# Will this change to a Trainium2 kernel pass its check?

The kernel runs 3 model parts in a row (vith, stable3, phimoe) on the 8 cores of one Trainium2 chip. It is written with Tile and Bass and kept as a source tree under src/, which a build step joins into one file. The check builds it, runs it in the instruction-level simulator with the race detector on, and compares the outputs with a reference. The source before the change passes.

## The change

~~~diff
--- a/src/common/sems.py
+++ b/src/common/sems.py
@@ -13,7 +13,7 @@
     "xo",
     "r_mix", "r_h20", "r_h20b", "r_h21", "r_h22",
     "r_in0", "r_in1", "r_in2", "r_in3", "r_in2b", "r_in3b", "r_m", "r_m2",
-    "r_n1", "r_n2", "r_h", "r_res",
+    "r_n1", "r_n2", "r_h", "r_h1", "r_res",
     "r_y00", "r_y01", "r_y02", "r_y10", "r_y11", "r_y12", "r_y20", "r_y21",
     "t_mix", "t_h20", "t_h2", "t_n", "t_h", "t_y", "t_cr",
     "t_p0", "t_p1", "t_p2", "t_q0", "t_q1", "t_m",
--- a/src/common/stream.py
+++ b/src/common/stream.py
@@ -2,7 +2,7 @@
 from src.stable3 import plan as stable3
 from src.vith import plan as vith
 ORDER = vith.FIRST + vith.SECOND + stable3.SMALL + phimoe.EARLY + vith.W_O + stable3.EARLY + vith.THIRD
-ORDER += phimoe.FIRST + phimoe.MIDDLE + stable3.LATE + phimoe.MIDDLE_B + phimoe.LATE_A0 + phimoe.LATE_B + phimoe.LATE_A1
+ORDER += phimoe.FIRST + phimoe.MIDDLE + stable3.LATE + phimoe.MIDDLE_B + phimoe.LATE_B + phimoe.LATE_A0 + phimoe.LATE_A1
 N = {name: n for n, name in enumerate(ORDER)}
 def load(k, name, dst, src, window=16, eng=None, **how):
     n, eng = N[name], eng or k.sp
--- a/src/phimoe/experts.py
+++ b/src/phimoe/experts.py
@@ -54,14 +54,15 @@
         lo = c * 1024 + u * 512
         yield slot[:, u, :], T.back2[:, i * 128 : i * 128 + 128], T.yx2[:, lo : lo + 512], True, True
 def landed(k, eng, last):
-    for n in range(N[last] - 7, N[last] + 1):
+    for n in range(N[last] - 11, N[last] + 1):
         eng.wait_ge(k.s.ld[n % 16], 16 * (n // 16 + 1))
 def ring(k, q, a, d):
     s = k.s
     return ((k.act, s.a_free, s.a_full, a, k.pa[a % 2]), (k.dve, s.d_free, s.d_full, d, k.pd[d % 2]))[q % 2]
 def gather(k, a, d):
-    s, n = k.s, N["hall"]
-    k.pe.wait_ge(s.ld[n % 16], 16 * (n // 16 + 1))
+    s = k.s
+    for n in (N["hall0"], N["hall1"]):
+        k.pe.wait_ge(s.ld[n % 16], 16 * (n // 16 + 1))
     for q in range(4):
         eng, free, full, n, slot = ring(k, q, a, d)
         k.pe.wait_ge(free, max(n - 1, 0))
--- a/src/phimoe/load.py
+++ b/src/phimoe/load.py
@@ -44,8 +44,9 @@
 def late(k, after_a):
     t, w = k.t, k.ins["phimoe_w_down"]
     k.sp.wait_ge(k.s.a_full, after_a)
-    k.sp.wait_ge(k.s.r_h, PAIR_GAIN)
-    load(k, "hall", t.hall[:], k.hall[:, :, :], window=8)
+    for i, arrived in enumerate((k.s.r_h, k.s.r_h1)):
+        k.sp.wait_ge(arrived, PAIR_GAIN)
+        load(k, f"hall{i}", t.hall[:, i], k.hall[:, i, :], window=8)
     for h in range(2):
         cols = slice(h * 1024, h * 1024 + 1024)
         load(k, f"dn02{h}", t.w_dn_a1[:, 0, cols], w[0, 256:384, cols], window=8)
--- a/src/phimoe/norm.py
+++ b/src/phimoe/norm.py
@@ -1,15 +1,16 @@
 from src.common import norm
 from src.common.exchange import SENT, push
 from src.phimoe.config import ROWS
+def part(k, n, after_a, quarters):
+    k.dve.wait_ge(k.s.a_free, after_a)
+    return norm.part(k, n, k.t.y1[ROWS, :2048], ROWS, 2048, quarters)
 def root(k, n, after_a):
-    for c in range(4):
-        k.dve.wait_ge(k.s.a_free, after_a[c // 2])
-        last = norm.part(k, n, k.t.y1[ROWS, :2048], ROWS, 2048, [c])
-    norm.root(k, n, ROWS, last)
+    norm.root(k, n, ROWS, part(k, n, after_a, range(2, 4)))
 def send(k, n):
     for sem in (k.s.t_p1, k.s.t_p2):
         k.dve.wait_ge(sem, 2 * SENT)
     norm.center(k, n, k.t.y1[ROWS, :2048], ROWS, k.t.h[ROWS, :])
     k.pool.wait_ge(k.s.n_xn, n + 1)
-    push(k, k.hall[:, :, :], k.t.h[ROWS, :], k.s.r_h, k.s.t_h, repeat="R (i p) n -> S (R p) i n", sizes={"i": 2})
+    for i, recv in enumerate((k.s.r_h, k.s.r_h1)):
+        push(k, k.hall[:, i, :], k.t.h[32 + 16 * i : 48 + 16 * i, :], recv, k.s.t_h, repeat="R p n -> S (R p) n")
 
--- a/src/phimoe/plan.py
+++ b/src/phimoe/plan.py
@@ -32,7 +32,7 @@
     "yx": (16384, (128, 2048), BF, 8, 9),
     "backs": (50944, (128, 8, 256), BF, 8, 9),
     "inbox4": (200576, (128, 2, 8, 128), BF, 8, 9),
-    "res": (198528, (128, 2, 256), BF, 7, 9),
+    "res": (177152, (128, 2, 256), BF, 7, 9),
     "y2": (199552, (128, 2, 2, 128), BF, 8, 9),
     "part4": (133120, (128, 2, 2048), BF, 8, 9),
     "yx2": (141312, (128, 2048), BF, 8, 9),
@@ -45,5 +45,5 @@
 MIDDLE_B = [f"up{x}{i}" for i in range(PIECES // 2 - 1, PIECES) for x in range(2)]
 LATE_A0 = ["dn00", "dn01"]
 LATE_B = [f"dn1{j}" for j in range(3)]
-LATE_A1 = ["hall", "dn020", "dn021", "dn03", "dn13"]
+LATE_A1 = ["hall0", "hall1", "dn020", "dn021", "dn03", "dn13"]
 
--- a/src/schedule.py
+++ b/src/schedule.py
@@ -8,7 +8,7 @@
 def settle(k):
     s, pool = k.s, k.pool
     vith_sends = (s.t_mix, 2), (s.t_h20, 1), (s.t_h2, 3), (s.t_n, 2), (s.t_p0, 2), (s.t_p1, 2), (s.t_p2, 2)
-    other_sends = (s.t_q0, 4), (s.t_q1, 4), (s.t_h, 1), (s.t_m, 2), (s.t_y, 10), (s.t_cr, 3), (s.hello, 1)
+    other_sends = (s.t_q0, 4), (s.t_q1, 4), (s.t_h, 2), (s.t_m, 2), (s.t_y, 10), (s.t_cr, 3), (s.hello, 1)
     for sem, n in vith_sends + other_sends:
         pool.wait_ge(sem, SENT * n)
 def store(k, out, src):
--- a/src/stable3/order.py
+++ b/src/stable3/order.py
@@ -7,11 +7,11 @@
 from src.stable3 import attend, finish, out_proj, qkv
 from src.vith import finish as vith_finish
 from src.vith import order as vith_order
-def chunk(k, i, c, a, d, held):
-    if c % 2 == 0:
-        return out_proj.project(k, i, c, a, held), d
-    d = out_proj.project(k, i, c, d, held)
-    out_proj.send(k, i, c // 2, a, d)
+def chunk(k, i, c, a, d, held, ring):
+    n = out_proj.project(k, i, c, (a, d)[ring], held, ring)
+    a, d = (a, n) if ring else (n, d)
+    if c % 2:
+        out_proj.send(k, i, c // 2, a, d)
     return a, d
 def scores(k, i, a, d, cols):
     for b in range(2):
@@ -25,49 +25,45 @@
     u = t + 1
     def also(place, a, d):
         return extra[place](a, d) if place in extra else (a, d)
-    a = qkv.project(k, "qk", t, a)
-    rows = a
-    a = qkv.project(k, "v", t, a)
+    a = rows = qkv.project(k, "qk", t, a)
     qkv.rotate(k, t, rows)
-    d = also("v", a, d)[1]
+    d = qkv.project(k, "v", t, d, by=k.dve)
+    a, d = also("v", a, d)
     qkv.project(k, "qk", u, a + 1, range(5))
     cols = qkv.columns(k, t, a)
     if t == 0:
         warm.table(k, FN.Exp)
     a = rows = qkv.project(k, "qk", u, a + 1, range(5, 10))
     a, d = also("qk", a, d)
+    qkv.rotate(k, u, rows)
     d = scored = scores(k, t, a, d, cols)
     a, d = also("scores", a, d)
-    qkv.project(k, "v", u, a, range(6))
-    qkv.rotate(k, u, rows)
-    d = lifted = attend.lift_tile(k, t, d, scored)
-    a = qkv.project(k, "v", u, a, range(6, 10))
+    a = qkv.project(k, "v", u, a)
     if t == 2:
         phimoe_load.late(k, a)
+    a = cols = qkv.columns(k, u, a)
+    d = lifted = attend.lift_tile(k, t, d, scored)
     a = weighed = weights(k, t, a, lifted)
-    a = cols = qkv.columns(k, u, a)
     a, d = also("weights", a, d)
+    d = attend.row_max(k, u, 0, d, cols)
+    a, d = also("maxima", a, d)
+    d = scored = attend.row_max(k, u, 1, d, cols)
     d = mixed = attend.values(k, t, d, weighed)
-    a, d = also("values", a, d)
-    d = attend.row_max(k, u, 0, d, cols)
+    d = lifted = attend.lift_tile(k, u, d, scored)
     a = flipped = out_proj.flip_mix(k, t, a, mixed)
-    d = scored = attend.row_max(k, u, 1, d, cols)
-    a, d = also("mix", a, d)
-    a, d = chunk(k, t, 0, a, d, flipped)
-    d = lifted = attend.lift_tile(k, u, d, scored)
     if t == 0:
         k.act.wait_ge(k.s.t_p0, 2 * SENT)
-    a, d = chunk(k, t, 1, a, d, flipped)
     a = weighed = weights(k, u, a, lifted)
-    a, d = chunk(k, t, 2, a, d, flipped)
+    for c, ring in enumerate((1, 0, 1)):
+        a, d = chunk(k, t, c, a, d, flipped, ring)
     d = mixed = attend.values(k, u, d, weighed)
-    a, d = chunk(k, t, 3, a, d, flipped)
+    a, d = chunk(k, t, 3, a, d, flipped, 0)
     a = flipped = out_proj.flip_mix(k, u, a, mixed)
     a, d = also("last", a, d)
     for c in range(4):
-        a, d = chunk(k, u, c, a, d, flipped)
-        if t == 0 and c == 0:
-            qkv.order_tokens(k, 1)
+        a, d = chunk(k, u, c, a, d, flipped, c % 2)
+    if t == 0:
+        qkv.order_tokens(k, 1)
     return a, d
 def first(k, a, d, y0):
     def second_rows(a, d):
@@ -79,9 +75,9 @@
     def third_rows(a, d):
         return a, vith_order.fold(k, 2, d)
     phimoe_load.middle_b(k)
-    a, d = pair(k, 0, a, d, v=second_rows, values=second_columns, last=third_rows)
+    a, d = pair(k, 0, a, d, v=second_rows, scores=second_columns, last=third_rows)
+    phimoe_load.late_b(k, d)
     phimoe_load.late_a0(k)
-    phimoe_load.late_b(k, d)
     vith_finish.send_rows(k, y0, (2, 0), d)
     return a, d
 def second(k, a, d, y1):
@@ -89,16 +85,18 @@
     def fold(a, d):
         a = finish.fold_rows(k, len(rows), a)
         rows.append(a)
-        if len(rows) == 2:
+        if len(rows) == 1:
+            phimoe_norm.part(k, 9, a, range(2))
+        else:
             finish.give_credit(k, a)
             phimoe_finish.send_input(k, a)
             finish.send_rows(k, y1, a)
         return a, d
     def norm(a, d):
-        phimoe_norm.root(k, 9, rows)
+        phimoe_norm.root(k, 9, rows[1])
         return a, d
     def send(a, d):
         phimoe_norm.send(k, 9)
         return a, d
-    return pair(k, 2, a, d, qk=fold, scores=fold, weights=norm, values=send)
+    return pair(k, 2, a, d, v=fold, qk=fold, weights=norm, maxima=send)
 
--- a/src/stable3/out_proj.py
+++ b/src/stable3/out_proj.py
@@ -12,9 +12,9 @@
     k.act.wait_ge(s.a_full, a + 1)
     k.act.copy(T.mT3[:, i % 2], out).then_inc(s.a_free, 1)
     return a + 1
-def project(k, i, c, n, after_a):
+def project(k, i, c, n, after_a, ring):
     s, T, pe = k.s, k.t, k.pe
-    eng, free, full, ps = ((k.act, s.a_free, s.a_full, k.pa), (k.dve, s.d_free, s.d_full, k.pd))[c % 2]
+    eng, free, full, ps = ((k.act, s.a_free, s.a_full, k.pa), (k.dve, s.d_free, s.d_full, k.pd))[ring]
     ps, sent = ps[n % 2], (s.t_q0, s.t_q1)[i % 2]
     if c == 0:
         pe.wait_ge(s.a_free, after_a)
@@ -39,8 +39,6 @@
 def send(k, i, h, after_a, after_d):
     s, T = k.s, k.t
     cols = slice(h * 1280, h * 1280 + 1280)
-    if i == 1 and h == 1:
-        k.pool.wait_ge(s.hn, 4)
     if i == 2 and h == 0:
         k.pool.wait_ge(s.cr2, GAIN)
     k.pool.wait_ge(s.a_free, after_a)
--- a/src/stable3/qkv.py
+++ b/src/stable3/qkv.py
@@ -23,13 +23,14 @@
     pool.memset(T.qk3[:, :, :HEADS, 80:82].bitcast(I32), 0)
     pool.memset(T.qk3[:, :, HEADS:, 80:82].bitcast(I32), ONE)
     pool.memset(T.qk3[:, :, :, 82:].bitcast(I32), 0).then_inc(k.s.cst_d, 1)
-def project(k, part, t, n, js=range(KT)):
-    s, T, pe, act = k.s, k.t, k.pe, k.act
-    slot, parts = k.pa[n % 2], {"qk": (0, 1), "v": (2,)}[part]
+def project(k, part, t, n, js=range(KT), by=None):
+    s, T, pe, act = k.s, k.t, k.pe, by or k.act
+    free, full, ring = (s.d_free, s.d_full, k.pd) if by else (s.a_free, s.a_full, k.pa)
+    slot, parts = ring[n % 2], {"qk": (0, 1), "v": (2,)}[part]
     if js[0] == 0:
         pe.wait_ge(s.hn, t + 1)
         pe.wait_ge(s.cb_d, 10)
-        pe.wait_ge(s.a_free, max(n - 1, 0))
+        pe.wait_ge(free, max(n - 1, 0))
     for j in js:
         tokens = T.hn[:, j, t * 128 : t * 128 + 128]
         for u, x in enumerate(parts):
@@ -38,12 +39,12 @@
         return n
     for u, x in enumerate(parts):
         op = pe.matmul(slot[:, u, :320], T.rows4[:], T.row3[:, :, x * 160 : x * 160 + 160], start=False, stop=True)
-    op.then_inc(s.a_full, 1)
+    op.then_inc(full, 1)
     act.wait_ge(s.cst_d, 3)
-    act.wait_ge(s.a_full, n + 1)
+    act.wait_ge(full, n + 1)
     heads = slot[:, : len(parts), :320].rearrange("p s (h e) -> p s h e", e=80)
     if part == "v":
-        act.copy(T.v3[:, t, :, :80], heads[:, 0]).then_inc(s.a_free, 1)
+        (act.tensor_copy if by else act.copy)(T.v3[:, t, :, :80], heads[:, 0]).then_inc(free, 1)
     else:
         act.wait_ge(s.rp, 2 * max(t - 1, 0))
         rot, rest = (x.rearrange("p (s h) e -> p s h e", s=2) for x in (T.rot[:, t % 2], T.qk3[:, t]))
~~~

## Review

The change splits the load of hall in two, reorders the stable3 pair, and moves the tile res. Which files make up src/, so that the files behind these changes can be opened?

~~~text
$ wc -l src/*
    1 src/NAME
  206 src/build.py
   28 src/common/arena.py
   54 src/common/consts.py
   32 src/common/exchange.py
    7 src/common/flip.py
   20 src/common/fold.py
   12 src/common/kernel.py
   25 src/common/norm.py
   28 src/common/sections.py
   21 src/common/sems.py
   38 src/common/softmax.py
   11 src/common/stream.py
    6 src/common/types.py
   12 src/common/warm.py
   13 src/main.py
    5 src/phimoe/config.py
  118 src/phimoe/experts.py
   31 src/phimoe/finish.py
   53 src/phimoe/further.py
   54 src/phimoe/load.py
   14 src/phimoe/norm.py
   27 src/phimoe/order.py
   48 src/phimoe/plan.py
   89 src/phimoe/route.py
   65 src/schedule.py
   39 src/stable3/attend.py
    1 src/stable3/config.py
   46 src/stable3/finish.py
   21 src/stable3/load.py
  103 src/stable3/order.py
   48 src/stable3/out_proj.py
   32 src/stable3/plan.py
   75 src/stable3/qkv.py
   35 src/stable3/weights.py
   35 src/vith/attend.py
    3 src/vith/config.py
   30 src/vith/embed.py
   43 src/vith/finish.py
   50 src/vith/load.py
   60 src/vith/mlp.py
   64 src/vith/norm2.py
  200 src/vith/order.py
   47 src/vith/out_proj.py
   43 src/vith/plan.py
   60 src/vith/prep.py
   32 src/vith/qkv.py
 2085 total
~~~

The listing shows src/phimoe/plan.py with 48 lines, which the change edits for the tile res and for LATE_A1. Which byte offset and which phases does each phimoe tile hold, and which of them lie near the new offset 177152 of res?

~~~text
$ cat -n src/phimoe/plan.py | sed -n '1,48p'
1	from concourse import mybir
2	from src.common.types import BF, F32
3	from src.phimoe.config import PIECES, SLOTS
4	TENSORS = {
5	    "gates": (8352, (128, 2, 2), BF, 0, 8),
6	    "gates_all": (8896, (128, 2, 16), BF, 0, 8),
7	    "chosen_all": (8960, (128, 2, 16), BF, 4, 8),
8	    "gates_f": (11808, (128, 4), F32, 4, 8),
9	    "chosen": (11840, (128, 4), F32, 4, 8),
10	    "chosen_b": (11872, (128, 4), BF, 4, 8),
11	    "count": (11904, (128, 1), mybir.dt.int32, 4, 8),
12	    "route": (11936, (128, 72), F32, 4, 8),
13	    "pick": (12224, (128, 2, 128), BF, 4, 8),
14	    "pick_g": (12736, (128, 2, 128), BF, 4, 8),
15	    "place_b": (13248, (128, 2, 16), BF, 4, 8),
16	    "slot": (13312, (128, 2), F32, 4, 9),
17	    "places": (14144, (16, 2, 128), BF, 4, 9),
18	    "w_gate0": (75776, (128, 16, 448), BF, 3, 8),
19	    "w_gate1": (90112, (128, 12, 448), BF, 3, 8),
20	    "w_gate1b": (100864, (128, 4, 448), BF, 4, 8),
21	    "w_upm": (104448, (128, 2, 16, 448), BF, 4, 8),
22	    "w_dn_b": (62720, (128, 3, 2048), BF, 7, 8),
23	    "w_dn_a0": (190336, (128, 2, 2048), BF, 7, 8),
24	    "w_dn_a1": (39936, (128, 2, 2048), BF, 8, 8),
25	    "h": (58624, (64, 2048), BF, 7, 7),
26	    "hall": (31744, (128, 2, 2048), BF, 8, 8),
27	    "seats": (186496, (16, 16, SLOTS), BF, 8, 9),
28	    "hid_rows": (4768, (128, 512), BF, 8, 8),
29	    "sg": (48128, (128, 448), F32, 8, 8),
30	    "hid4": (29696, (128, 4, 128), BF, 8, 8),
31	    "hxT": (25600, (128, 16, 128), BF, 8, 8),
32	    "yx": (16384, (128, 2048), BF, 8, 9),
33	    "backs": (50944, (128, 8, 256), BF, 8, 9),
34	    "inbox4": (200576, (128, 2, 8, 128), BF, 8, 9),
35	    "res": (198528, (128, 2, 256), BF, 7, 9),
36	    "y2": (199552, (128, 2, 2, 128), BF, 8, 9),
37	    "part4": (133120, (128, 2, 2048), BF, 8, 9),
38	    "yx2": (141312, (128, 2048), BF, 8, 9),
39	    "extra": (145408, (128, 2048), BF, 8, 9),
40	    "back2": (149504, (128, 256), BF, 8, 9),
41	}
42	EARLY = ["g_p", "b_p", "gates", "gates_all"]
43	FIRST = [f"gate0{i}" for i in range(PIECES)] + [f"gate1{i}" for i in range(PIECES - 2)]
44	MIDDLE = [f"gate1{i}" for i in range(PIECES - 2, PIECES)] + [f"up{x}{i}" for i in range(PIECES // 2 - 1) for x in range(2)]
45	MIDDLE_B = [f"up{x}{i}" for i in range(PIECES // 2 - 1, PIECES) for x in range(2)]
46	LATE_A0 = ["dn00", "dn01"]
47	LATE_B = [f"dn1{j}" for j in range(3)]
48	LATE_A1 = ["hall", "dn020", "dn021", "dn03", "dn13"]
~~~

res moves from 198528 to 177152 and has 1024 bytes, as (128, 2, 256) BF over phases 7 to 9, while w_dn_a0 starts at 190336. Which stable3 tiles lie in bytes 177152 to 178176, and in which phases?

~~~text
$ cat -n src/stable3/plan.py | sed -n '1,32p'
1	from src.common.types import BF, F32
2	TENSORS = {
3	    "row3": (9856, (128, 2, 480), BF, 2, 7),
4	    "bcol": (11776, (128, 20, 32), BF, 0, 2),
5	    "cs": (15616, (128, 4, 20), BF, 0, 7),
6	    "sn": (15776, (128, 4, 20), BF, 0, 7),
7	    "angles": (15936, (128, 2, 4, 10), BF, 0, 7),
8	    "raw3": (101376, (128, 3, 2, 10, 320), BF, 0, 3),
9	    "w3": (31744, (128, 10, 3, 320), BF, 2, 7),
10	    "tmp3": (195456, (128, 2, 960), F32, 2, 3),
11	    "alln": (190336, (128, 2, 8, 10, 32), BF, 4, 6),
12	    "hn": (200576, (128, 10, 512), BF, 4, 7),
13	    "w_o3": (16384, (128, 3, 2560), BF, 5, 7),
14	    "P3a0": (162816, (128, 2, 384), BF, 5, 7),
15	    "P3a1": (55040, (128, 2, 384), BF, 5, 7),
16	    "P3b0": (56576, (128, 2, 512), BF, 5, 7),
17	    "P3b1": (186496, (128, 2, 512), BF, 6, 7),
18	    "qkT3": (133120, (128, 8, 512), BF, 5, 7),
19	    "qk3": (141312, (128, 4, 8, 128), BF, 5, 7),
20	    "v3": (149504, (128, 4, 4, 81), BF, 5, 7),
21	    "part3": (152576, (128, 2, 2560), BF, 6, 7),
22	    "y1": (178816, (64, 2560), BF, 7, 9),
23	    "y1b": (20480, (128, 2, 2, 320), BF, 8, 9),
24	    "mix3": (4768, (128, 4, 384), BF, 4, 7),
25	    "inbox3": (165376, (128, 2, 2560), BF, 5, 9),
26	    "mT3": (175616, (128, 2, 3, 128), BF, 5, 7),
27	    "rot": (210816, (128, 2, 8, 20), F32, 5, 7),
28	    "turn": (2848, (128, 2, 8, 20), F32, 5, 7),
29	}
30	SMALL = ["g_s", "b_s", "cos", "sin"]
31	EARLY = ["q0", "q1", "k0", "k1", "v0", "v1"]
32	LATE = ["w_o30", "w_o31", "w_o32"]
~~~

In src/stable3/plan.py mT3 is (128, 2, 3, 128) BF, 1536 bytes from 175616, so it ends at 177152, and y1 begins at 178816; the new res ends at 178176, clear of both. Which vith tiles lie there?

~~~text
$ cat -n src/vith/plan.py | sed -n '1,43p'
1	from src.common.types import BF, F32
2	TENSORS = {
3	    "b_qkv": (2848, (1, 3, 160), BF, 0, 0),
4	    "row_qkv": (3808, (128, 3, 160), BF, 0, 0),
5	    "bcol_a": (4768, (128, 10, 32), BF, 0, 0),
6	    "hT": (16384, (128, 10, 768), BF, 0, 0),
7	    "xn": (31744, (128, 2, 1280), BF, 0, 0),
8	    "w_raw": (44544, (128, 3, 10, 160), BF, 0, 0),
9	    "w_qkv": (54144, (128, 3, 10, 160), BF, 0, 0),
10	    "xs": (190336, (128, 6, 1280), BF, 0, 0),
11	    "qk": (36864, (128, 6, 4, 128), BF, 0, 1),
12	    "v": (63744, (128, 6, 2, 81), BF, 0, 1),
13	    "qkT": (65696, (128, 4, 768), BF, 0, 1),
14	    "P": (16384, (128, 2, 6, 768), BF, 1, 1),
15	    "w_o": (75776, (128, 10, 1280), BF, 0, 2),
16	    "w_up": (139776, (128, 10, 640), BF, 0, 4),
17	    "w_down": (152576, (128, 5, 1280), BF, 0, 4),
18	    "own": (165376, (96, 1280), BF, 0, 2),
19	    "b_o": (205696, (96, 1280), BF, 0, 2),
20	    "b_down": (208256, (96, 1280), BF, 0, 3),
21	    "xo": (190336, (96, 1280), F32, 1, 2),
22	    "got": (167936, (96, 8, 160), BF, 1, 2),
23	    "mix": (170496, (128, 6, 160), BF, 1, 2),
24	    "mT": (172416, (128, 10, 96), BF, 2, 2),
25	    "h2": (174336, (96, 1280), BF, 2, 2),
26	    "h2T": (176896, (128, 3, 10, 2, 16), BF, 2, 4),
27	    "x1": (178816, (96, 1280), F32, 2, 6),
28	    "all2": (16384, (128, 3, 8, 10, 2, 16), BF, 2, 4),
29	    "h2r": (183936, (128, 2, 1280), BF, 2, 3),
30	    "hid0": (50944, (128, 5, 256), BF, 3, 4),
31	    "hid1": (53504, (128, 5, 256), BF, 3, 4),
32	    "part0": (56064, (128, 1280), BF, 3, 4),
33	    "part1": (58624, (128, 1280), BF, 3, 6),
34	    "part2": (61184, (128, 1280), BF, 3, 6),
35	    "inbox": (64256, (128, 2, 2, 1280), BF, 3, 6),
36	    "y0": (183936, (96, 1280), BF, 4, 8),
37	    "n1": (186496, (96, 1280), BF, 4, 5),
38	    "nT": (189056, (128, 2, 10, 32), BF, 3, 6),
39	}
40	FIRST = ["x0a", "x0b", "x1", "w_q", "w_k", "b_q", "b_k", "x2", "x3", "x4", "x5", "w_v", "b_v", "g_a", "b_a"]
41	SECOND = [f"own{t}" for t in range(6)] + ["g_m", "b_m", "b_up", "b_o", "b_down"]
42	W_O = ["w_o0", "w_o1"]
43	THIRD = ["w_up", "w_down"]
~~~

In src/vith/plan.py h2T (176896, phases 2 to 4) covers the new res bytes only before phase 7, so by these three plans the new offset is free; x1, y0 and n1 lie higher. In send in src/stable3/out_proj.py, what did the wait on hn of 4 that the change drops stand before?

~~~text
$ cat -n src/stable3/out_proj.py | sed -n '1,48p'
1	from src.common.exchange import GAIN, SENT, scatter_tile
2	from src.common.flip import blocks
3	from src.common.stream import N
4	def flip_mix(k, i, a, after_d):
5	    s, T, pe = k.s, k.t, k.pe
6	    out = blocks(k.pa[a % 2], 3, 128)
7	    pe.wait_ge(s.d_free, after_d)
8	    pe.wait_ge(s.a_free, max(a - 1, 0))
9	    for j in range(3):
10	        op = pe.transpose(out[:, j, :], T.mix3[:, i, j * 128 : j * 128 + 128], T.eye[:])
11	    op.then_inc(s.a_full, 1)
12	    k.act.wait_ge(s.a_full, a + 1)
13	    k.act.copy(T.mT3[:, i % 2], out).then_inc(s.a_free, 1)
14	    return a + 1
15	def project(k, i, c, n, after_a):
16	    s, T, pe = k.s, k.t, k.pe
17	    eng, free, full, ps = ((k.act, s.a_free, s.a_full, k.pa), (k.dve, s.d_free, s.d_full, k.pd))[c % 2]
18	    ps, sent = ps[n % 2], (s.t_q0, s.t_q1)[i % 2]
19	    if c == 0:
20	        pe.wait_ge(s.a_free, after_a)
21	        pe.wait_ge(s.cst, 5)
22	        for w in ("w_o30", "w_o31", "w_o32"):
23	            pe.wait_ge(s.ld[N[w] % 16], 16 * (N[w] // 16 + 1))
24	    pe.wait_ge(free, max(n - 1, 0))
25	    for u in range(2):
26	        lo = c * 640 + u * 320
27	        for j in range(3):
28	            op = pe.matmul(ps[:, u, :320], T.mT3[:, i % 2, j, :], T.w_o3[:, j, lo : lo + 320], start=j == 0, stop=j == 2)
29	    op.then_inc(full, 1)
30	    eng.wait_ge(full, n + 1)
31	    if i >= 2:
32	        eng.wait_ge(sent, 2 * SENT)
33	    out = T.part3[:, i % 2, c * 640 : c * 640 + 640].rearrange("p (u n) -> p u n", u=2)
34	    (eng.copy if eng is k.act else eng.tensor_copy)(out, ps[:, :, :320]).then_inc(free, 1)
35	    return n + 1
36	def arrived(k, i):
37	    s = k.s
38	    return ((s.r_in2, s.r_in3), (s.r_in2b, s.r_in3b))[i % 2]
39	def send(k, i, h, after_a, after_d):
40	    s, T = k.s, k.t
41	    cols = slice(h * 1280, h * 1280 + 1280)
42	    if i == 1 and h == 1:
43	        k.pool.wait_ge(s.hn, 4)
44	    if i == 2 and h == 0:
45	        k.pool.wait_ge(s.cr2, GAIN)
46	    k.pool.wait_ge(s.a_free, after_a)
47	    k.pool.wait_ge(s.d_free, after_d)
48	    scatter_tile(k, T.inbox3[:, i % 2, cols], T.part3[:, i % 2, cols], arrived(k, i)[h], (s.t_q0, s.t_q1)[i % 2])
~~~

In src/stable3/out_proj.py the pool waited for hn of 4 before the tile 1, half 1 send; lines 31 and 32 still guard part3 by t_q0 or t_q1. The setter of hn is not shown there. In src/stable3/qkv.py, which engine orders the tokens?

~~~text
$ cat -n src/stable3/qkv.py | sed -n '1,75p'
1	from src.common.exchange import GAIN
2	from src.common.flip import blocks
3	from src.common.stream import N
4	from src.common.types import I32, ONE, OP
5	from src.stable3.config import HEADS, KT
6	def order_tokens(k, g):
7	    s, T = k.s, k.t
8	    k.pool.wait_ge((s.r_n1, s.r_n2)[g], GAIN)
9	    for t in range(2 * g, 2 * g + 2):
10	        src = T.alln[:, g, :, :, t % 2 * 16 : t % 2 * 16 + 16].rearrange("p r j q -> p j r q")
11	        k.pool.tensor_copy(T.hn[:, :, t * 128 : t * 128 + 128].rearrange("p j (r q) -> p j r q", r=8), src).then_inc(s.hn, 1)
12	def prepare(k, after_a):
13	    T, pool = k.t, k.pool
14	    pool.memset(T.mix3[:, :, 320:], 0.0)
15	    for n in ("cos", "sin"):
16	        pool.wait_ge(k.s.ld[N[n] % 16], 16 * (N[n] // 16 + 1))
17	    for h in range(2):
18	        half = slice(h * 10, h * 10 + 10)
19	        pool.tensor_copy(T.cs[:, :, half], T.angles[:, 0])
20	        pool.tensor_scalar(T.sn[:, :, half], T.angles[:, 1], 2.0 * h - 1.0, None, OP.mult)
21	    pool.wait_ge(k.s.a_full, after_a)
22	    pool.memset(T.v3[:, :, :, 80:81], 1.0)
23	    pool.memset(T.qk3[:, :, :HEADS, 80:82].bitcast(I32), 0)
24	    pool.memset(T.qk3[:, :, HEADS:, 80:82].bitcast(I32), ONE)
25	    pool.memset(T.qk3[:, :, :, 82:].bitcast(I32), 0).then_inc(k.s.cst_d, 1)
26	def project(k, part, t, n, js=range(KT)):
27	    s, T, pe, act = k.s, k.t, k.pe, k.act
28	    slot, parts = k.pa[n % 2], {"qk": (0, 1), "v": (2,)}[part]
29	    if js[0] == 0:
30	        pe.wait_ge(s.hn, t + 1)
31	        pe.wait_ge(s.cb_d, 10)
32	        pe.wait_ge(s.a_free, max(n - 1, 0))
33	    for j in js:
34	        tokens = T.hn[:, j, t * 128 : t * 128 + 128]
35	        for u, x in enumerate(parts):
36	            pe.matmul(slot[:, u, :320], tokens, T.w3[:, j, x], start=j == 0, stop=False)
37	    if js[-1] < KT - 1:
38	        return n
39	    for u, x in enumerate(parts):
40	        op = pe.matmul(slot[:, u, :320], T.rows4[:], T.row3[:, :, x * 160 : x * 160 + 160], start=False, stop=True)
41	    op.then_inc(s.a_full, 1)
42	    act.wait_ge(s.cst_d, 3)
43	    act.wait_ge(s.a_full, n + 1)
44	    heads = slot[:, : len(parts), :320].rearrange("p s (h e) -> p s h e", e=80)
45	    if part == "v":
46	        act.copy(T.v3[:, t, :, :80], heads[:, 0]).then_inc(s.a_free, 1)
47	    else:
48	        act.wait_ge(s.rp, 2 * max(t - 1, 0))
49	        rot, rest = (x.rearrange("p (s h) e -> p s h e", s=2) for x in (T.rot[:, t % 2], T.qk3[:, t]))
50	        act.copy(rot, heads[:, :, :, :20])
51	        act.copy(rest[:, :, :, 20:80], heads[:, :, :, 20:]).then_inc(s.a_free, 1)
52	    return n + 1
53	def rotate(k, t, after_a):
54	    s, T, dve = k.s, k.t, k.dve
55	    cs, sn = (x[:, t, :].unsqueeze(1).to_broadcast([128, 8, 20]) for x in (T.cs, T.sn))
56	    rot, turn = T.rot[:, t % 2], T.turn
57	    dve.wait_ge(s.cst_d, 3)
58	    dve.wait_ge(s.a_free, after_a)
59	    dve.wait_ge(s.rp, 2 * t)
60	    dve.tensor_tensor(turn[:, 0], rot, cs, OP.mult)
61	    dve.tensor_tensor(turn[:, 1, :, :10], rot[:, :, 10:], sn[:, :, :10], OP.mult)
62	    dve.tensor_tensor(turn[:, 1, :, 10:], rot[:, :, :10], sn[:, :, 10:], OP.mult).then_inc(s.rp, 1)
63	    dve.wait_ge(s.rp, 2 * t + 1)
64	    dve.tensor_tensor(T.qk3[:, t, :, :20], turn[:, 0], turn[:, 1], OP.add).then_inc(s.rp, 1)
65	def columns(k, t, a):
66	    s, T = k.s, k.t
67	    out = blocks(k.pa[a % 2], 8, 128)
68	    k.pe.wait_ge(s.rp, 2 * t + 2)
69	    k.pe.wait_ge(s.a_free, max(a - 1, 0))
70	    for i in range(8):
71	        op = k.pe.transpose(out[:, i, :], T.qk3[:, t, i, :], T.eye[:])
72	    op.then_inc(s.a_full, 1)
73	    k.act.wait_ge(s.a_full, a + 1)
74	    k.act.copy(T.qkT3[:, :, t * 128 : t * 128 + 128], out).then_inc(s.a_free, 1)
75	    return a + 1
~~~

In src/stable3/qkv.py the pool in order_tokens reads alln and adds to hn; alln is 10240 bytes at 190336, and w_dn_a0 lies over the first 8192 of them. What does sp wait for in late_a0, late_b and late in src/phimoe/load.py?

~~~text
$ cat -n src/phimoe/load.py | sed -n '1,54p'
1	import concourse.bass as bass
2	from src.common.exchange import GAIN, PAIR_GAIN, SENT
3	from src.common.stream import load
4	from src.phimoe import experts
5	from src.phimoe.config import PIECES
6	from src.phimoe.plan import FIRST, MIDDLE, MIDDLE_B
7	from src.vith.load import column
8	def early(k):
9	    column(k, "g_p", k.ins["phimoe_g_m"])
10	    column(k, "b_p", k.ins["phimoe_b_m"])
11	    gates = k.ins["phimoe_gates"].rearrange("(i p) x -> p i x", p=128)
12	    load(k, "gates", k.t.gates[:], gates[:, :, bass.ds(k.pid * 2, 2)])
13	    load(k, "gates_all", k.t.gates_all[:], gates)
14	def piece(k, n, x, i, window):
15	    T, m = k.t, 16 // PIECES
16	    w = k.ins[f"phimoe_w_{n}"][x].rearrange("(p j) n -> p j n", p=128)[:, m * i : m * i + m]
17	    load(k, f"{n}{x}{i}", experts.block(k, n, x, slice(m * i, m * i + m)), w, window=window)
18	def first(k, after_d):
19	    k.sp.wait_ge(k.s.d_full, after_d)
20	    k.sp.wait_ge(k.s.r_h22, GAIN)
21	    for name in FIRST:
22	        piece(k, "gate", int(name[4]), int(name[5]), 4)
23	def middle(k, after_a):
24	    k.sp.wait_ge(k.s.a_free, after_a)
25	    k.sp.wait_ge(k.s.cb_d, 10)
26	    k.sp.wait_ge(k.s.r_in0, 2 * GAIN)
27	    for name in MIDDLE:
28	        piece(k, name[:-2], int(name[-2]), int(name[-1]), 5)
29	def middle_b(k):
30	    k.sp.wait_ge(k.s.r_n1, GAIN)
31	    for name in MIDDLE_B:
32	        piece(k, "up", int(name[2]), int(name[3]), 5)
33	def late_a0(k):
34	    k.sp.wait_ge(k.s.hn, 4)
35	    for j in range(2):
36	        load(k, f"dn0{j}", k.t.w_dn_a0[:, j], k.ins["phimoe_w_down"][0, j * 128 : j * 128 + 128, :], window=4)
37	def late_b(k, after_d):
38	    t, w = k.t, k.ins["phimoe_w_down"]
39	    for sem in (k.s.t_p1, k.s.t_p2, k.s.t_q1):
40	        k.sp.wait_ge(sem, 2 * SENT)
41	    k.sp.wait_ge(k.s.d_full, after_d)
42	    for j in range(3):
43	        load(k, f"dn1{j}", t.w_dn_b[:, j], w[1, j * 128 : j * 128 + 128, :], window=4)
44	def late(k, after_a):
45	    t, w = k.t, k.ins["phimoe_w_down"]
46	    k.sp.wait_ge(k.s.a_full, after_a)
47	    k.sp.wait_ge(k.s.r_h, PAIR_GAIN)
48	    load(k, "hall", t.hall[:], k.hall[:, :, :], window=8)
49	    for h in range(2):
50	        cols = slice(h * 1024, h * 1024 + 1024)
51	        load(k, f"dn02{h}", t.w_dn_a1[:, 0, cols], w[0, 256:384, cols], window=8)
52	    for x in range(2):
53	        load(k, f"dn{x}3", t.w_dn_a1[64 * x : 64 * x + 64, 1], w[x, 384:, :], window=8)
54	    experts.landed(k, k.sp, "dn13")
~~~

In src/phimoe/load.py late_a0 waits for hn of 4 on sp itself, so w_dn_a0 over alln keeps a guard without the dropped pool wait; late waits for a_full, then r_h. The change calls send_input of src/phimoe/finish.py at the qk place instead of the scores place. What pushes fill res, and what do they wait for?

~~~text
$ cat -n src/phimoe/finish.py | sed -n '1,31p'
1	from src.common.exchange import GAIN, push, to_first
2	from src.common.types import OP
3	from src.phimoe.config import ROWS
4	def send_input(k, after_a):
5	    k.pool.wait_ge(k.s.a_free, after_a)
6	    for h in range(2):
7	        dst, src = k.t.res[:, :, h * 128 : h * 128 + 128], k.t.y1[ROWS, h * 1024 : h * 1024 + 1024]
8	        push(k, dst, src, k.s.r_res, k.s.t_y, rearrange="R (i p) (S n) -> S (R p) i n", sizes={"i": 2, "S": 8})
9	def send_experts(k, h, after_a, after_d):
10	    k.pool.wait_ge(k.s.a_free, after_a)
11	    k.pool.wait_ge(k.s.d_free, after_d)
12	    src = k.t.yx[:, h * 1024 : h * 1024 + 1024]
13	    push(k, k.t.inbox4[:, h], src, (k.s.r_m, k.s.r_m2)[h], k.s.t_m, rearrange="R p (S n) -> S p R n", sizes={"S": 8})
14	def combine(k, h, i, d, after_d):
15	    s, T, pe, dve = k.s, k.t, k.pe, k.dve
16	    out = k.pd[d % 2][:, 0, :128]
17	    if i == 0:
18	        pe.wait_ge((s.r_m, s.r_m2)[h], GAIN)
19	        dve.wait_ge(s.r_res, 2 * GAIN)
20	    pe.wait_ge(s.d_free, max(d - 1, after_d))
21	    for r in range(8):
22	        op = pe.matmul(out, T.backs[:, r, i * 128 : i * 128 + 128], T.inbox4[:, h, r], start=r == 0, stop=r == 7)
23	    op.then_inc(s.d_full, 1)
24	    dve.wait_ge(s.d_full, d + 1)
25	    dve.tensor_tensor(T.y2[:, h, i], out, T.res[:, i, h * 128 : h * 128 + 128], OP.add).then_inc(s.d_free, 1)
26	    return d + 1
27	def send_output(k, h, after_d, y2):
28	    k.pool.wait_ge(k.s.d_free, after_d)
29	    dst = y2[h][:, :].rearrange("(i p) (r n) -> r p i n", i=2, r=8)
30	    for rank, send in to_first(k):
31	        send(dst[rank], k.t.y2[:, h], (k.s.r_y20, k.s.r_y21)[h], k.s.t_y, own=False)
~~~

The change moves fold_rows to the v and qk places and gives the credit there. In src/stable3/finish.py, which ring and receive counts does fold_rows use, and which box slots does it read?

~~~text
$ cat -n src/stable3/finish.py | sed -n '1,46p'
1	from src.common.exchange import GAIN, credit, to_first
2	from src.common.fold import chunk, sums
3	from src.stable3.out_proj import arrived
4	def fold_rows(k, h, a):
5	    s, T, pe, act, rows, slot = k.s, k.t, k.pe, k.act, slice(32, 64), k.pa[a % 2]
6	    for i in range(2):
7	        pe.wait_ge(arrived(k, i)[h], GAIN)
8	    pe.wait_ge(s.a_free, max(a - 1, 0))
9	    sums(k, slot, T.inbox3, 1280 * h, 320, last=False)
10	    for c in range(4):
11	        op = pe.matmul(slot[chunk(c), 0, :320], T.eye[:96, rows], T.y0[:, 320 * c : 320 * c + 320], start=False, stop=True)
12	    op.then_inc(s.a_full, 1)
13	    act.wait_ge(s.a_full, a + 1)
14	    for c in range(4):
15	        lo = 1280 * h + 320 * c
16	        op = act.copy(T.y1[rows, lo : lo + 320], slot[chunk(c), 0, :320])
17	    op.then_inc(s.a_free, 1)
18	    return a + 1
19	def fold_tile(k, i, a):
20	    s, T, pe, act, slot = k.s, k.t, k.pe, k.act, k.pa[a % 2]
21	    pe.wait_ge(s.a_free, max(a - 1, 0))
22	    for h in range(2):
23	        pe.wait_ge(arrived(k, i)[h], 2 * GAIN)
24	        for c in range(4):
25	            out, lo = slot[chunk(c), h, :320], 320 * c
26	            pe.matmul(out, T.sel[:, i, :], T.inbox3[:, i, 1280 * h + lo : 1280 * h + lo + 320], start=True, stop=False)
27	            op = pe.matmul(out, T.eye[:96, 64:96], T.y0[:, lo : lo + 320], start=False, stop=True)
28	    op.then_inc(s.a_full, 1)
29	    act.wait_ge(s.a_full, a + 1)
30	    act.copy(T.y1b[:, i], slot[:, :, :320]).then_inc(s.a_free, 1)
31	    return a + 1
32	def give_credit(k, after_a):
33	    k.pool.wait_ge(k.s.a_free, after_a)
34	    credit(k, k.s.cr2)
35	def send_rows(k, y1, after_a):
36	    k.pool.wait_ge(k.s.a_free, after_a)
37	    dst = y1[:, :].rearrange("(i r p) n -> r i p n", i=2, r=8)
38	    for rank, send in to_first(k):
39	        send(dst[rank], k.t.y1[32:64, :], k.s.r_y10, k.s.t_y)
40	def send_tile(k, i, y1, after_a):
41	    k.pool.wait_ge(k.s.a_free, after_a)
42	    dst = y1[i][:, :].rearrange("(r p) (h c n) -> r c p h n", r=8, h=2, c=4)
43	    for rank, send in to_first(k):
44	        for c in range(4):
45	            lo = 32 * c + 16 * i
46	            send(dst[rank, c], k.t.y1b[lo : lo + 16, i], (k.s.r_y11, k.s.r_y12)[i], k.s.t_y, quarter=c)
~~~

Old res (198528) lay over alln, so the hn wait of 4 likely stopped a peer that holds every tile 1 send from writing res there; src/stable3/finish.py folds on PE after receipt. In src/stable3/attend.py, which buffers and waits do row_max, lift_tile, weights and values use, given v3 now comes from dve for t?

~~~text
$ cat -n src/stable3/attend.py | sed -n '1,39p'
1	from src.common.flip import blocks
2	from src.common.softmax import exp_scores, lift, multiply, neg_max, weigh
3	from src.common.types import AX
4	from src.stable3.config import HEADS
5	def tile(x, h, i):
6	    return x[:, h, i * 128 : i * 128 + 128]
7	def weights_of(k, i, b):
8	    T = k.t
9	    return ((T.P3a0, T.P3a1), (T.P3b0, T.P3b1))[i % 2][b]
10	def row_max(k, i, b, d, after_a):
11	    T, ps, n = k.t, k.pd[d % 2], (i + 1) * 128
12	    k.pe.wait_ge(k.s.a_free, after_a)
13	    pieces = []
14	    for x in range(2):
15	        h = 2 * b + x
16	        pieces.append((ps[:, x, :n], tile(T.qkT3, h, i), T.qkT3[:, HEADS + h, :n], True, False))
17	        pieces.append((ps[:, x, n - 128 : n], T.eye[:], T.low[:], False, True))
18	    return neg_max(k, d, pieces, ps[:, :, :n], T.qk3[:, i, 2 * b : 2 * b + 2, 80], AX.X)
19	def lift_tile(k, i, d, scored):
20	    T, flat = k.t, blocks(k.pd[d % 2], 4, 128)
21	    return lift(k, d, max(scored, d - 1), flat, [T.qk3[:, i, h, :] for h in range(HEADS)], flat, T.qkT3[:, :HEADS, i * 128 : i * 128 + 128])
22	def weights(k, i, b, a, after_d):
23	    T, ps, n = k.t, k.pa[a % 2], (i + 1) * 128
24	    k.pe.wait_ge(k.s.d_free, after_d)
25	    pieces = []
26	    for x in range(2):
27	        h = 2 * b + x
28	        for j in range(i + 1):
29	            pieces.append((ps[:, x, j * 128 : j * 128 + 128], tile(T.qkT3, HEADS + h, j), tile(T.qkT3, h, i), True, j < i))
30	        pieces.append((ps[:, x, n - 128 : n], T.eye[:], T.lowT[:], False, True))
31	    return exp_scores(k, a, pieces, [(weights_of(k, i, b)[:, :, :n], ps[:, :, :n])])
32	def values(k, i, d, after_a):
33	    s, T, pe = k.s, k.t, k.pe
34	    sums = k.pd[d % 2][:, 0, :324].rearrange("p (h e) -> p h e", e=81)
35	    pe.wait_ge(s.a_free, after_a)
36	    pe.wait_ge(s.d_free, max(d - 1, 0))
37	    pieces = [(sums[:, h, :], tile(weights_of(k, i, h // 2), h % 2, j), T.v3[:, j, h, :], j == 0, j == i) for h in range(HEADS) for j in range(i + 1)]
38	    multiply(k, pieces).then_inc(s.d_full, 1)
39	    return weigh(k, d, 4 + i, sums, 4, T.mix3[:, i, :320].rearrange("p (h e) -> p h e", e=80))
~~~

In src/stable3/attend.py values waits for d_free of d - 1, past the dve copy into v3, and row_max for u reads query bytes of u that lift for t leaves alone. The placement of res at 177152 rests on how phases turn into live ranges. In src/common/arena.py, what checks overlap?

~~~text
$ cat -n src/common/arena.py | sed -n '1,28p'
1	from concourse import mybir
2	from src.common.consts import TENSORS as CONSTS
3	from src.phimoe.plan import TENSORS as PHIMOE
4	from src.stable3.plan import TENSORS as STABLE3
5	from src.vith.plan import TENSORS as VITH
6	BASE, END = 16640, 229344
7	TABLE = {**CONSTS, **VITH, **STABLE3, **PHIMOE}
8	def size(shape, dtype):
9	    n = mybir.dt.size(dtype)
10	    for d in shape[1:]:
11	        n *= d
12	    return n
13	def check_plan():
14	    rows = [(o, o + size(sh, dt), a, b, n) for n, (o, sh, dt, a, b) in TABLE.items()]
15	    for i, (lo, hi, a, b, n) in enumerate(rows):
16	        assert lo % 32 == 0 and BASE + hi <= END, (n, lo, hi)
17	        for lo2, hi2, a2, b2, m in rows[:i]:
18	            assert hi <= lo2 or hi2 <= lo or b < a2 or b2 < a, f"{n} {lo}-{hi} phases {a}-{b} and {m} {lo2}-{hi2} phases {a2}-{b2}"
19	def place(k):
20	    check_plan()
21	    nc = k.nc
22	    k.close.enter_context(nc.sbuf_tensor("arena", [128, END - BASE], mybir.dt.uint8))
23	    k.t = type("Tensors", (), {})()
24	    for name, (offset, shape, dtype, _, _) in TABLE.items():
25	        setattr(k.t, name, nc.alloc_sbuf_tensor_at(name, list(shape), dtype, offset=BASE + offset))
26	    k.pa, k.pd = ([nc.alloc_psum_tensor(f"{r}{i}", [128, 2, 512], mybir.dt.float32) for i in range(2)] for r in ("pa", "pd"))
27	def deep(k, a):
28	    return (k.pa[0], k.pd[0], k.pa[1], k.pd[1])[a % 4], max(a - 3, 0)
~~~

check_plan in src/common/arena.py tests res against all tiles of the table. late_b now runs ahead of the hn wait of 4 and w_dn_b lies over inbox. In src/common/fold.py, does PE or dve read inbox, and which count orders that read before the load?

~~~text
$ cat -n src/common/fold.py | sed -n '1,20p'
1	from src.common.types import OP
2	def chunk(c):
3	    return slice(32 * c, 32 * c + 32)
4	def sums(k, slot, inbox, lo, width, last=True, sel=None):
5	    sel = sel or k.t.sel
6	    for i in range(2):
7	        for c in range(4):
8	            cols = slice(lo + c * width, lo + c * width + width)
9	            op = k.pe.matmul(slot[chunk(c), 0, :width], sel[:, i, :], inbox[:, i, cols], start=i == 0, stop=i == 1 and last)
10	    return op
11	def fold(k, d, inbox, lo, width, recv, arrivals, add, out, sel):
12	    s, pe, dve, slot = k.s, k.pe, k.dve, k.pd[d % 2]
13	    pe.wait_ge(recv, arrivals)
14	    pe.wait_ge(s.d_free, max(d - 1, 0))
15	    sums(k, slot, inbox, lo, width, sel=sel).then_inc(s.d_full, 1)
16	    dve.wait_ge(s.d_full, d + 1)
17	    for c in range(4):
18	        op = dve.tensor_tensor(out(c), slot[chunk(c), 0, :width], add(c), OP.add)
19	    op.then_inc(s.d_free, 1)
20	    return d + 1
~~~

In src/common/fold.py PE reads inbox and then adds d_full, so the d_full wait of late_b, which is kept, orders that read before the w_dn_b load. The receive increment of a half-size hall push was not shown and stays open. Does the changed kernel pass the check?

## Verdict

1. The change moves res to 177152, drops the pool wait on hn of 4, delays order_tokens(1), swaps late_b and late_a0, splits the hall push and load, and moves v of t to dve.
2. Old res (198528) lay over alln (190336 to 200576). A peer holding every tile 1 send could write it, so the dropped wait guarded alln. New res ends at 178176, between mT3 (ends 177152) and y1 (178816); h2T ends in phase 4, and check_plan tests the rest.
3. w_dn_a0 over alln: late_a0 still waits for hn of 4 on sp. w_dn_b over part2 and inbox: late_b keeps t_p1, t_p2, t_q1 and d_full, and PE reads inbox in fold.
4. v3 by dve: values waits for d_free of d - 1, past that copy. Slots follow the (a, d) counters; send waits for both rings, and each engine waits for t_q before it rewrites part3.
5. P3b0 over part0: act still waits for t_p0 before weights of u. hall over w3: late waits for a_full after v of u.
6. Loads: ORDER matches issue order; landed covers 12 numbers, enough for 3 + 2 + 6. settle waits for two t_h sends.
7. The heaviest risk is early remote writes once the hn wait is gone; step 2 closes it. Open: whether a 16-row push into hall also gives PAIR_GAIN; likely it does. Passes.

Forecast: passes.

## The check

~~~text
tile_stack_vith_stable3_phimoe.py: 45 modules, 1925 lines
Relative error of output 0 in the simulator: 3.502e-03
Relative error of output 1 in the simulator: 5.018e-03
Relative error of output 2 in the simulator: 6.048e-03
1 passed
~~~

## What the pass rests on

The check passed, so the increment question resolved without a failure. The lines read make the offset of res the choice that lets the pool drop its wait on hn of 4. Does the changed kernel still pass when res alone returns to 198528, the bytes it shared with alln?

The safety rests on res at 177152. A peer pushes into res once its fold_rows has received the tile 1 sends of all cores. Those sends now precede order_tokens(1) on pool, and the second of them no longer waits for hn of 4. At 198528 res lies in the second half of alln (195456 to 200576), which order_tokens(1) reads. The plan check accepts this, because alln ends in phase 6 and res begins in phase 7. No wait that was read then orders the peer's write after the local read, so a data race should appear.

~~~diff
--- a/src/phimoe/plan.py
+++ b/src/phimoe/plan.py
@@ -32,7 +32,7 @@
     "yx": (16384, (128, 2048), BF, 8, 9),
     "backs": (50944, (128, 8, 256), BF, 8, 9),
     "inbox4": (200576, (128, 2, 8, 128), BF, 8, 9),
-    "res": (177152, (128, 2, 256), BF, 7, 9),
+    "res": (198528, (128, 2, 256), BF, 7, 9),
     "y2": (199552, (128, 2, 2, 128), BF, 8, 9),
     "part4": (133120, (128, 2, 2048), BF, 8, 9),
     "yx2": (141312, (128, 2048), BF, 8, 9),
~~~

The build should succeed, and the simulator should stop with a RaceCondition between the remote write of res by the send_input push and the pool's tensor_copy read of alln in order_tokens, src/stable3/qkv.py line 11.

~~~text
tile_stack_vith_stable3_phimoe.py: 45 modules, 1925 lines
E   concourse.bass_interp.WorkerRaceCondition: Worker process crashed during simulation: 1 (exit code 1), 2 (exit code 1), 3 (exit code 1), 4 (exit code 1), 5 (exit code 1), 6 (exit code 1), 7 (exit code 1), 8 (exit code 1)
E   Worker 1 raised bass_rust.RaceCondition: Multi-core race on timed_kernel/res_202: prior op issued by core 0, current op issued by core 4 (detected on core 0)
E   WRITE(timed_kernel/res_202) without proper synchronization with prior op READ(timed_kernel/alln_154) which is core 0 Pool instruction #46, but this WRITE is only synchronized with core 0 Pool instructions through #45.
E   Prior Instruction I-4376 :  PL TensorCopy wait:S[r_n2]>=16 out=[dt.bfloat16@timed_kernel/hn_155_set+256:[[5120, 128], [512, 10], [1, 128]]] in=[dt.bfloat16@timed_kernel/alln_154_set+2560:[[5120, 128], [32, 10], [320, 8], [1, 16]]]  update:S[hn]++1 layer=timed_kernel
E   Current Instruction I-7493 :  PL RemoteDMABroadcastHostgenTriggerAnt wait:S[a_free]>=89 out=[dt.bfloat16@timed_kernel/res_202_set:[[512, 128], [256, 2], [1, 128]]] in=[dt.bfloat16@timed_kernel/y1_165_set+81920:[[2560, 32], [1, 1024]]] contiguous_bytes=256 remote_sem=143 remote_sem_name=r_res local_sem_update=SyncUpdate(sync_type='semaphore', id=157, ant_name='t_y', update_mode='sem-add-imm', update_value=16, update_reg=None) src_stride_d=256 src_stride_i=4194304 src_stride_j=262144 dst_stride_s=4194304 dst_stride_i=512 dst_stride_j=262144 dim_i=2 dim_j=16 dst_shared=False cce=0 cce_dtype=0 replica_group_size=8 port_peer_only=False  layer=timed_kernel
E   Prior READ AP: PhysicalAccessPattern(ap=[[5120, 128], [32, 10], [320, 8], [1, 16]], offset=2560, dtype=dt.bfloat16, dynamic_ap_info=None, memref='timed_kernel/alln_154', memsetref='timed_kernel/alln_154_set', shape_register=None, bass_ap=None)
E   Current WRITE AP: PhysicalAccessPattern(ap=[[512, 16], [256, 2], [1, 128]], offset=32768, dtype=dt.bfloat16, dynamic_ap_info=None, memref='timed_kernel/res_202', memsetref='timed_kernel/res_202_set', shape_register=None, bass_ap=None)
E   Shadow view of prior READ:1625
E   Shadow view of current WRITE:1859
E   Prior Instruction Traceback:
E     File "test_sim_stack_vith_stable3_phimoe.py", line 1161, in test_tile_stack_vith_stable3_phimoe
E       _rtest()
E     File "test_sim_stack_vith_stable3_phimoe.py", line 867, in test_tile_stack_vith_stable3_phimoe
E       _ret = tile_stack_vith_stable3_phimoe_kernel(tc, ins, outs)
E     File "src/main.py:13, in tile_stack_vith_stable3_phimoe_kernel
E       schedule__run(common_kernel__open_kernel(tc, ins, outs))
E     File "src/schedule.py:37, in schedule__run
E       a, d = stable3_order__first(k, a, d, y0)
E     File "src/stable3/order.py:78, in stable3_order__first
E       a, d = stable3_order__pair(k, 0, a, d, v=second_rows, scores=second_columns, last=third_rows)
E     File "src/stable3/order.py:66, in stable3_order__pair
E       stable3_qkv__order_tokens(k, 1)
E     File "src/stable3/qkv.py:11, in stable3_qkv__order_tokens
E       k.pool.tensor_copy(T.hn[:, :, t * 128 : t * 128 + 128].rearrange("p j (r q) -> p j r q", r=8), src).then_inc(s.hn, 1)
E   Current Instruction Traceback:
E     File "test_sim_stack_vith_stable3_phimoe.py", line 1161, in test_tile_stack_vith_stable3_phimoe
E       _rtest()
E     File "test_sim_stack_vith_stable3_phimoe.py", line 867, in test_tile_stack_vith_stable3_phimoe
E       _ret = tile_stack_vith_stable3_phimoe_kernel(tc, ins, outs)
E     File "src/main.py:13, in tile_stack_vith_stable3_phimoe_kernel
E       schedule__run(common_kernel__open_kernel(tc, ins, outs))
E     File "src/schedule.py:43, in schedule__run
E       a, d = stable3_order__second(k, a, d, y1[0])
E     File "src/stable3/order.py:101, in stable3_order__second
E       return stable3_order__pair(k, 2, a, d, v=fold, qk=fold, weights=norm, maxima=send)
E     File "src/stable3/order.py:37, in stable3_order__pair
E       a, d = also("qk", a, d)
E     File "src/stable3/order.py:27, in also
E       return extra[place](a, d) if place in extra else (a, d)
E     File "src/stable3/order.py:92, in fold
...
E       k.pool.remote_dma_broadcast_einops(dst, src, recv, sent, **pattern)
E     File "concourse/bass.py", line 830, in remote_dma_broadcast_einops
E   (The other workers' errors are in this exception's `raised`, and on stderr.)
1 failed
~~~

## Why

In src/phimoe/plan.py the change moves res from 198528 to 177152, out of alln's bytes. In src/stable3/out_proj.py it drops the pool's wait on hn of 4 before tile 1's second send, and in src/stable3/order.py order_tokens(1) now follows both sends. A peer pushes into res after its fold_rows has waited for these sends. The changed kernel passed. With res alone back at 198528 the run raised RaceCondition: core 4's push wrote res on core 0, unsynchronized with core 0's pool TensorCopy reading alln. The runs do not part the dropped wait from the later order_tokens(1), nor test the split hall push, v on dve or swapped loads apart. Here res over alln held with order_tokens(1) and the hn wait before tile 1's second send, raced with order_tokens(1) after it and no such wait, while separate bytes held.

Read before the verdict: src/phimoe/plan.py:1-48, src/stable3/plan.py:1-32, src/vith/plan.py:1-43, src/stable3/out_proj.py:1-48, src/stable3/qkv.py:1-75, src/phimoe/load.py:1-54, src/phimoe/finish.py:1-31, src/stable3/finish.py:1-46, src/stable3/attend.py:1-39, src/common/arena.py:1-28, src/common/fold.py:1-20.
